# Will this change to a Trainium2 kernel pass its check?

The kernel runs 3 model parts in a row (beit, qwen317, starcoder3) on the 8 cores of one Trainium2 chip. It is written with Tile and Bass and kept as a source tree under src/, which a build step joins into one file. The check builds it, runs it in the instruction-level simulator with the race detector on, and compares the outputs with a reference. The source before the change passes.

## The change

~~~diff
--- a/src/beit/tail.py
+++ b/src/beit/tail.py
@@ -4,7 +4,7 @@
 from src.common.kit import ACT, ADD, MUL
 SEMS = ("t_p", "t_d", "t_a", "t_g", "y_sent")
 SUM = (1, 2, 5, 6, 7)
-REMOTE = ("y_in0", "y_in1", "ss_in0", "ss_in1", "y0_in0", "y0_in1")
+REMOTE = ("y_in0", "y_in1", "ss_in0", "ss_in1", "y0_in")
 LAND = (16, 16, 16, 32, 48)
 def reduce_pe(k, a):
     nc, s = k.nc.tensor, k.sem
@@ -66,8 +66,10 @@
     nc, s = k.nc.scalar, k.sem
     nc.wait_ge(s["t_p"], a + 8)
     nc.activation(k.sb("b_y0")[:, a, :], k.bank_bf(a % 2)[:, 0:128], ACT.Copy).then_inc(s["t_a"], 1)
-def rows_pool(k, a):
-    k.nc.gpsimd.wait_ge(k.sem["t_a"], a + 5)
-    out = k.y0_all[ORDER[a] * 128 : ORDER[a] * 128 + 128, :]
-    exchange.spread(k, out, k.sb("b_y0")[:, a, :], "R (j q) f -> S (R q) (j f)", f"y0_in{int(a >= EARLY)}", "sent", q=16)
+def rows_pool(k):
+    def place(a):
+        tile = k.y0_all[ORDER[a] * 128 : ORDER[a] * 128 + 128, :]
+        return lambda rank: tile[16 * rank : 16 * rank + 16, :].rearrange("q (j f) -> j q f", j=FT)
+    k.nc.gpsimd.wait_ge(k.sem["t_a"], 9)
+    exchange.to_first(k, [(place(a), k.sb("b_y0")[:, a, :]) for a in range(TILES)], "y0_in")
 
--- a/src/common/counts.py
+++ b/src/common/counts.py
@@ -1,4 +1,4 @@
-SEMS = ("root", "flip", "stat", "sent", "end1", "end2", "end3")
+SEMS = ("root", "flip", "stat", "sent", "first_sent", "end1", "end2", "end3")
 ROOT_LN1, ROOT_LN2, ROOT_QIN, ROOT_QK, ROOT_QMLP, ROOT_STAR = 0, 5, 6, 8, 10, 12
 STAT_LN1, STAT_LN2, STAT_QMLP, STAT_STAR = 0, 5, 6, 8
 
--- a/src/common/exchange.py
+++ b/src/common/exchange.py
@@ -1,16 +1,27 @@
-from src.common.kit import GROUP
+from concourse.replica_groups import get_dma_mask_from_physical, logical_to_physical_core_id
+from src.common.kit import CORES
 LANDED, SENT = 16, 16
+ENGINES = (16, 16, 16, 16, 8, 8, 8, 8)
+FIRST = sum(ENGINES)
 def spread(k, out, src, pattern, landed, sent, **sizes):
     k.nc.gpsimd.remote_dma_broadcast_einops(out, src, k.sem[landed], k.sem[sent], repeat=pattern, sizes=sizes or None)
 def scatter(k, out, src, pattern, landed, sent, **sizes):
     k.nc.gpsimd.remote_dma_broadcast_einops(out, src, k.sem[landed], k.sem[sent], rearrange=pattern, sizes=sizes or None)
-def broadcast(k, out, src, **word):
-    with k.tc.collective(replica_groups=GROUP, shared_outs=[out], sems=1) as cc:
-        (recv,) = cc.sems
-        inc = cc.remote_dma_broadcast_einops(out, src, remote_sem=recv, **word)
-        cc.wait_inc(recv, inc, acquire=[out])
-def gather(k, out, src, pattern, **sizes):
-    broadcast(k, out, src, repeat=pattern, sizes=sizes or None)
-def alltoall(k, out, src, pattern, **sizes):
-    broadcast(k, out, src, rearrange=pattern, sizes=sizes or None)
+def to_first(k, sends, landed):
+    for arm in k.nc.gpsimd.switch_core_id(n=128):
+        rank = arm.logical % CORES
+        first = logical_to_physical_core_id(arm.logical - rank, arm.node_id_4)
+        engines = get_dma_mask_from_physical(arm.pa.phys, first)
+        assert engines.bit_count() == ENGINES[rank], (arm, rank)
+        for out, src in sends:
+            k.nc.gpsimd.remote_dma(out(rank), src, k.sem[landed], k.sem["first_sent"], pid=first % CORES, routing_id=arm.pa.rid, dma_engine_mask=engines)
+def first_waits(k, engine, landed, count, sent=0):
+    for arm in engine.switch_core_id(n=128):
+        rank = arm.logical % CORES
+        if sent:
+            engine.wait_ge(k.sem["first_sent"], sent * ENGINES[rank])
+        if rank == 0:
+            engine.wait_ge(k.sem[landed], count * FIRST)
+        elif not sent:
+            engine.nop()
 
--- a/src/main.py
+++ b/src/main.py
@@ -47,6 +47,7 @@
         k.sem = sems.take(tc, LOCAL, REMOTE)
         used = [n for n in plan.tensors if n not in (*second.FIRST_USED, *third.FIRST_USED)]
         end1, end2, end3 = (k.sem[f"end{n}"] for n in (1, 2, 3))
+        rank = nc.sync.partition_id()
         with tc.tile_critical(name="attention", done={(end1, 1): k.memory(used)}):
             first.sp(k)
             first.pe(k)
@@ -60,7 +61,8 @@
             second.dve(k)
             second.pool(k)
         nc.sync.dma_start(out=outs[1][:, :], in_=k.y1_all[:, :])
-        nc.sync.dma_start(out=outs[0][:, :], in_=k.y0_all[:, :])
+        with tc.If(rank == 0):
+            nc.sync.dma_start(out=outs[0][:, :], in_=k.y0_all[:, :])
         with tc.tile_critical(name="last", done={(end3, 1): [*k.memory(third.USED), k.y2_all[:, :]]}):
             third.sp(k)
             third.pe(k)
--- a/src/sections/second.py
+++ b/src/sections/second.py
@@ -1,6 +1,6 @@
 from src.beit import tail as b_tail
 from src.beit.load import END as BEIT_END
-from src.common import mlp, stream
+from src.common import exchange, mlp, stream
 from src.qwen import load as q_load
 from src.qwen import mlp as q_mlp
 from src.star import load as s_load
@@ -66,8 +66,7 @@
     s_norm.norm_dve(k, 1)
     mlp.down_dve(k, S, 0)
 def pool(k):
-    for a in range(5):
-        b_tail.rows_pool(k, a)
+    b_tail.rows_pool(k)
     mlp.down_pool(k, Q, 0)
     s_norm.norm_pool(k, 0)
     mlp.down_pool(k, Q, 1)
@@ -83,7 +82,8 @@
     for name, count in (("m_ed", 7), ("m_ea", 7), ("f_p", 6)):
         sp.wait_ge(k.sem[name], count)
     sp.nop().then_inc(k.sem["end2"], 1)
-    for name, count in (("y0_in0", 32), ("y0_in1", 48), ("y1_in", 64)):
+    exchange.first_waits(k, sp, "y0_in", 5)
+    for name, count in (("y1_in", 64),):
         sp.wait_ge(k.sem[name], count)
     sp.nop().then_inc(k.sem["end2"], 1)
 
--- a/src/sections/third.py
+++ b/src/sections/third.py
@@ -3,7 +3,7 @@
 S = s_mlp.M
 FIRST_USED = ("s_y2",)
 USED = ("spread", "vecs2", "m_hid", "s_h_all", "s_wup", "s_wdown", "s_part", "s_recv", "s_res", "s_y2")
-SENDS = {"a_sent": 5, "h_sent": 4, "d_sent": 5, "y_sent": 4, "p_sent": 6, "sent": 19}
+SENDS = {"a_sent": 5, "h_sent": 4, "d_sent": 5, "y_sent": 4, "p_sent": 6, "sent": 14}
 def pe(k):
     s_mlp.up_pe(k, 3)
     s_mlp.up_pe(k, 4)
@@ -29,5 +29,6 @@
         sp.wait_ge(k.sem[f"y2_in{a}"], 48)
     for name, n in SENDS.items():
         sp.wait_ge(k.sem[name], n * exchange.SENT)
+    exchange.first_waits(k, sp, "y0_in", 5, sent=5)
     sp.nop().then_inc(k.sem["end3"], 1)
 
~~~

## Review

The change sends BEiT output rows to the first core alone, with a new semaphore first_sent and per-rank waits. This look asks how src/main.py places y0_all, takes semaphores and orders the output copies against the critical sections.

~~~text
$ cat -n src/main.py | sed -n '1,80p'
1	from concourse import mybir
2	from src.beit import attn as b_attn
3	from src.beit import fold as b_fold
4	from src.beit import ln1 as b_ln1
5	from src.beit import load as b_load
6	from src.beit import mlp as b_mlp
7	from src.beit import oproj as b_oproj
8	from src.beit import plan as b_plan
9	from src.beit import tail as b_tail
10	from src.common import arena, consts, counts, mlp, sems, stream
11	from src.common.kit import BF, Kit
12	from src.common.layout import CONSTS, W1
13	from src.qwen import attn as q_attn
14	from src.qwen import load as q_load
15	from src.qwen import oproj as q_oproj
16	from src.qwen import plan as q_plan
17	from src.qwen import qkv as q_qkv
18	from src.star import mlp as s_mlp
19	from src.star import norm as s_norm
20	from src.sections import first, second, third
21	from src.star import plan as s_plan
22	ALL = ("core_a", "core_b", "hbm")
23	def input_shard_spec():
24	    spec = {f"beit_w_{n}": (None, ALL) for n in ("q", "k", "v", "up")}
25	    spec |= {f"beit_b_{n}": (ALL,) for n in ("q", "k", "v", "up")}
26	    spec |= {"beit_pos_bias": (ALL, None), "beit_w_down": (ALL, None)}
27	    spec |= {f"qwen317_w_{n}": (None, ALL) for n in ("q", "k", "v", "gate", "up")}
28	    spec |= {f"qwen317_w_{n}": (ALL, None) for n in ("o", "down")}
29	    spec |= {"starcoder3_w_up": (None, ALL), "starcoder3_b_up": (ALL,), "starcoder3_w_down": (ALL, None)}
30	    return spec
31	LOCAL = [*stream.names(), *counts.SEMS, *consts.SEMS, *b_load.SEMS, *b_fold.SEMS, *b_ln1.SEMS, *b_attn.SEMS, *b_oproj.SEMS, *b_mlp.SEMS, *b_tail.SEMS,
32	         *q_load.SEMS, *q_qkv.SEMS, *q_attn.SEMS, *q_oproj.SEMS, *mlp.SEMS, *s_norm.SEMS, *s_mlp.SEMS]
33	REMOTE = [*b_attn.REMOTE, *b_oproj.REMOTE, *b_mlp.REMOTE, *b_tail.REMOTE, *q_oproj.REMOTE, *mlp.REMOTE, *s_norm.REMOTE, *s_mlp.REMOTE]
34	def tile_stack_beit_qwen317_starcoder3_kernel(tc, ins, outs):
35	    nc = tc.nc
36	    base = -(-nc.sbuf_base // 32) * 32
37	    with nc.sbuf_tensor([128, arena.SIZE], mybir.dt.uint8) as slab:
38	        plan = arena.Arena(nc, slab, base, arena.psum_tensor(nc))
39	        rows, end = arena.stack(CONSTS, *consts.rows())
40	        assert end <= W1, end
41	        for part in (rows, b_plan.plan(), q_plan.plan(), s_plan.plan()):
42	            plan.place(part)
43	        k = Kit(tc, ins, outs, plan)
44	        k.y0_all = nc.dram_tensor("y0_all", [640, 1024], BF)
45	        k.y1_all = nc.dram_tensor("y1_all", [256, 2048], BF)
46	        k.y2_all = nc.dram_tensor("y2_all", [256, 3072], BF)
47	        k.sem = sems.take(tc, LOCAL, REMOTE)
48	        used = [n for n in plan.tensors if n not in (*second.FIRST_USED, *third.FIRST_USED)]
49	        end1, end2, end3 = (k.sem[f"end{n}"] for n in (1, 2, 3))
50	        with tc.tile_critical(name="attention", done={(end1, 1): k.memory(used)}):
51	            first.sp(k)
52	            first.pe(k)
53	            first.act(k)
54	            first.dve(k)
55	            first.pool(k)
56	        with tc.tile_critical(name="hidden", done={(end2, 1): k.memory(second.USED), (end2, 2): [k.y0_all[:, :], k.y1_all[:, :]]}):
57	            second.sp(k)
58	            second.pe(k)
59	            second.act(k)
60	            second.dve(k)
61	            second.pool(k)
62	        nc.sync.dma_start(out=outs[1][:, :], in_=k.y1_all[:, :])
63	        nc.sync.dma_start(out=outs[0][:, :], in_=k.y0_all[:, :])
64	        with tc.tile_critical(name="last", done={(end3, 1): [*k.memory(third.USED), k.y2_all[:, :]]}):
65	            third.sp(k)
66	            third.pe(k)
67	            third.act(k)
68	            third.dve(k)
69	            third.pool(k)
70	        nc.sync.dma_start(out=outs[2][:, :], in_=k.y2_all[:, :])
~~~

Lines 56 and 63 show y0_all released at end2 value 2 and copied on sync between the hidden and last criticals. This look asks which rows each rank owns, how b_y0 is written, and in which order src/beit/tail.py handles its semaphores.

~~~text
$ cat -n src/beit/tail.py | sed -n '1,80p'
1	from src.beit.config import EARLY, FT, ORDER, TILES
2	from src.common import exchange, rows
3	from src.common.consts import column
4	from src.common.kit import ACT, ADD, MUL
5	SEMS = ("t_p", "t_d", "t_a", "t_g", "y_sent")
6	SUM = (1, 2, 5, 6, 7)
7	REMOTE = ("y_in0", "y_in1", "ss_in0", "ss_in1", "y0_in0", "y0_in1")
8	LAND = (16, 16, 16, 32, 48)
9	def reduce_pe(k, a):
10	    nc, s = k.nc.tensor, k.sem
11	    nc.wait_ge(s[f"d_in{min(a, EARLY)}"], LAND[a] if a < EARLY else LAND[TILES - 1])
12	    if a == 2:
13	        nc.wait_ge(s["d_ea"], TILES)
14	    if a > 2:
15	        nc.wait_ge(s["t_a"], a)
16	    for j in range(FT):
17	        mm = nc.matmul(bank(k, a)[:, j * 16 : (j + 1) * 16], k.sb("b_recv")[:, a, j * 128 : (j + 1) * 128], k.sb("pick")[:, 0:16], start=True, stop=True)
18	    mm.then_inc(s["t_p"], 1)
19	def bank(k, a):
20	    return k.bank((0, 1, 3, 4, 5)[a])
21	def reduce_dve(k, a):
22	    nc, s, tmp = k.nc.vector, k.sem, k.sb("b_ytmp")[:, a % 2, :, :]
23	    nc.wait_ge(s["t_p"], SUM[a])
24	    if a >= 2:
25	        nc.wait_ge(s["t_d"], 2 * a - 2)
26	    scale = k.sb("b_lsmT")[:].unsqueeze(2).to_broadcast([128, FT, 16])
27	    nc.tensor_tensor(tmp, bank(k, a)[:, 0:128].rearrange("p (j q) -> p j q", q=16), scale, MUL).then_inc(s["t_d"], 1)
28	    nc.wait_ge(s["t_d"], 2 * a + 1)
29	    nc.tensor_tensor(k.sb("b_y0T")[:, a, :], tmp.rearrange("p j q -> p (j q)"), k.sb("b_xbT")[:, a, :, :].rearrange("p j q -> p (j q)"), ADD).then_inc(s["t_d"], 1)
30	def square_act(k, a):
31	    nc, s = k.nc.scalar, k.sem
32	    nc.wait_ge(s["t_d"], 2 * a + 2)
33	    nc.activation(k.sb("b_ysq")[:, a, :], k.sb("b_y0T")[:, a, :], ACT.Square).then_inc(s["t_a"], 1)
34	def square_pe(k, a):
35	    nc, s = k.nc.tensor, k.sem
36	    nc.wait_ge(s["t_a"], a + 1)
37	    nc.wait_ge(s["d_ea" if a else "d_ed"], 3)
38	    for j in range(FT):
39	        mm = nc.matmul(k.bank(4 + a)[0:16, 0:1], k.sb("b_ysq")[:, a, j * 16 : (j + 1) * 16], k.sb("ones")[:, 0:1], start=j == 0, stop=j == FT - 1)
40	    mm.then_inc(s["t_p"], 1)
41	def square_out(k, a):
42	    nc, s = k.nc.scalar, k.sem
43	    nc.wait_ge(s["t_p"], a + 3)
44	    nc.activation(k.sb("q_ss")[:, a : a + 1], k.bank(4 + a)[0:16, 0:1], ACT.Copy).then_inc(s["t_a"], 1)
45	def gain_dve(k, a):
46	    nc, s = k.nc.vector, k.sem
47	    nc.wait_ge(s["t_d"], 2 * a + 2)
48	    out = k.sb("b_hg")[:, a, :].rearrange("p (n c) -> p n c", n=2)
49	    for n in range(2):
50	        op = nc.tensor_tensor(rows.tiles(out[:, n, :]), rows.tiles(k.sb("b_y0T")[:, a, :]), rows.each_token(column(k, "qwen317_g_a", 8 * n, 8), 8), MUL)
51	    op.then_inc(s["t_g"], 1)
52	def early_pool(k, a):
53	    k.nc.gpsimd.wait_ge(k.sem["t_g"], a + 1)
54	    exchange.spread(k, k.sb("q_h_all")[:, a, :, :], k.sb("b_hg")[:, a, :], "R p t -> S p R t", f"y_in{a}", "y_sent")
55	def square_pool(k, a):
56	    k.nc.gpsimd.wait_ge(k.sem["t_a"], a + 3)
57	    exchange.spread(k, k.sb("q_ss_all")[:, a : a + 1], k.sb("q_ss")[:, a : a + 1], "R q c -> S (R q) c", f"ss_in{a}", "y_sent")
58	def rows_pe(k, a):
59	    nc, s = k.nc.tensor, k.sem
60	    nc.wait_ge(s["t_d"], 2 * a + 2)
61	    nc.wait_ge(s["q_un"], 2)
62	    if a >= 2:
63	        nc.wait_ge(s["t_a"], a + 3)
64	    nc.transpose(k.bank_bf(a % 2)[:, 0:128], k.sb("b_y0T")[:, a, :], k.sb("ident")[:]).then_inc(s["t_p"], 1)
65	def rows_act(k, a):
66	    nc, s = k.nc.scalar, k.sem
67	    nc.wait_ge(s["t_p"], a + 8)
68	    nc.activation(k.sb("b_y0")[:, a, :], k.bank_bf(a % 2)[:, 0:128], ACT.Copy).then_inc(s["t_a"], 1)
69	def rows_pool(k, a):
70	    k.nc.gpsimd.wait_ge(k.sem["t_a"], a + 5)
71	    out = k.y0_all[ORDER[a] * 128 : ORDER[a] * 128 + 128, :]
72	    exchange.spread(k, out, k.sb("b_y0")[:, a, :], "R (j q) f -> S (R q) (j f)", f"y0_in{int(a >= EARLY)}", "sent", q=16)
~~~

This look asks what stands on the pe, act, dve and pool queues of the hidden section in src/sections/second.py.

~~~text
$ cat -n src/sections/second.py | sed -n '1,80p'
1	from src.beit import tail as b_tail
2	from src.beit.load import END as BEIT_END
3	from src.common import mlp, stream
4	from src.qwen import load as q_load
5	from src.qwen import mlp as q_mlp
6	from src.star import load as s_load
7	from src.star import mlp as s_mlp
8	from src.star import norm as s_norm
9	Q, S = q_mlp.M, s_mlp.M
10	FIRST_USED = ("q_recv", "q_y1T", "q_y1", "m_hid", "m_silu", "s_mom", "s_t", "s_h", "s_h_all", "s_wup", "s_wdown", "s_bd", "s_res", "s_part", "s_recv")
11	USED = (*FIRST_USED, "b_y0", "ident", "pick", "ones32", "twos32", "eps5", "eps6", "warm", "vecs2", "q_h2_all", "q_wgu", "q_wdown", "q_part", "q_x1T",
12	        "r_sq", "r_g", "r_tok", "r_rs")
13	def pe(k):
14	    for u in (0, 1, 2):
15	        q_mlp.up_pe(k, u)
16	    mlp.down_pe(k, Q, 0)
17	    q_mlp.up_pe(k, 3)
18	    s_norm.sum_pe(k, 0)
19	    q_mlp.up_pe(k, 4)
20	    s_norm.total_pe(k, 0)
21	    q_mlp.up_pe(k, 5)
22	    mlp.down_pe(k, Q, 1)
23	    s_norm.rows_pe(k, 0)
24	    s_mlp.up_pe(k, 0)
25	    s_mlp.up_pe(k, 1)
26	    s_norm.sum_pe(k, 1)
27	    s_mlp.up_pe(k, 2)
28	    s_norm.total_pe(k, 1)
29	    mlp.down_pe(k, S, 0)
30	    s_norm.rows_pe(k, 1)
31	def act(k):
32	    k.warm("Silu", 3)
33	    for u in (0, 1, 2):
34	        q_mlp.up_act(k, u)
35	    mlp.down_act(k, Q, 0)
36	    q_mlp.up_act(k, 3)
37	    s_norm.out_act(k, 0)
38	    q_mlp.up_act(k, 4)
39	    s_norm.root_act(k, 0)
40	    k.warm("Silu", 6)
41	    q_mlp.up_act(k, 5)
42	    mlp.down_act(k, Q, 1)
43	    s_norm.rows_act(k, 0)
44	    k.warm("Gelu_apprx_tanh", 4)
45	    for u in (0, 1):
46	        s_mlp.up_act(k, u)
47	    s_norm.out_act(k, 1)
48	    s_mlp.up_act(k, 2)
49	    s_norm.root_act(k, 1)
50	    k.warm("Gelu_apprx_tanh", 5)
51	    mlp.down_act(k, S, 0)
52	    s_norm.rows_act(k, 1)
53	def dve(k):
54	    for u in (0, 1, 2):
55	        q_mlp.up_dve(k, u)
56	    mlp.down_dve(k, Q, 0)
57	    q_mlp.up_dve(k, 3)
58	    s_norm.out_dve(k, 0)
59	    q_mlp.up_dve(k, 4)
60	    s_norm.moments_dve(k, 0)
61	    s_norm.norm_dve(k, 0)
62	    q_mlp.up_dve(k, 5)
63	    mlp.down_dve(k, Q, 1)
64	    s_norm.out_dve(k, 1)
65	    s_norm.moments_dve(k, 1)
66	    s_norm.norm_dve(k, 1)
67	    mlp.down_dve(k, S, 0)
68	def pool(k):
69	    for a in range(5):
70	        b_tail.rows_pool(k, a)
71	    mlp.down_pool(k, Q, 0)
72	    s_norm.norm_pool(k, 0)
73	    mlp.down_pool(k, Q, 1)
74	    s_norm.rows_pool(k, 0)
75	    s_mlp.bias_pool(k, 0)
76	    s_norm.norm_pool(k, 1)
77	    mlp.down_pool(k, S, 0)
78	    s_norm.rows_pool(k, 1)
79	    s_mlp.bias_pool(k, 1)
80	def sp(k):
~~~

In the pool list of src/sections/second.py, lines 69 to 70 show rows_pool ahead of the down and norm sends; tail.py line 70 waits on t_a. Hazards: b_y0 reuse, landed totals, queue blocking, and unwritten outs[0] elsewhere. The added wait in src/sections/third.py counts first_sent and y0_in before end3, so this look asks what that file orders ahead of it on sp, and which sends its table counts.

~~~text
$ cat -n src/sections/third.py | sed -n '1,40p'
1	from src.common import exchange, mlp
2	from src.star import mlp as s_mlp
3	S = s_mlp.M
4	FIRST_USED = ("s_y2",)
5	USED = ("spread", "vecs2", "m_hid", "s_h_all", "s_wup", "s_wdown", "s_part", "s_recv", "s_res", "s_y2")
6	SENDS = {"a_sent": 5, "h_sent": 4, "d_sent": 5, "y_sent": 4, "p_sent": 6, "sent": 19}
7	def pe(k):
8	    s_mlp.up_pe(k, 3)
9	    s_mlp.up_pe(k, 4)
10	    s_mlp.sum_pe(k, 0)
11	    s_mlp.up_pe(k, 5)
12	    mlp.down_pe(k, S, 1)
13	    s_mlp.sum_pe(k, 1)
14	def act(k):
15	    for u in (3, 4, 5):
16	        s_mlp.up_act(k, u)
17	    mlp.down_act(k, S, 1)
18	def dve(k):
19	    s_mlp.rows_dve(k, 0)
20	    mlp.down_dve(k, S, 1)
21	    s_mlp.rows_dve(k, 1)
22	def pool(k):
23	    s_mlp.rows_pool(k, 0)
24	    mlp.down_pool(k, S, 1)
25	    s_mlp.rows_pool(k, 1)
26	def sp(k):
27	    sp = k.nc.sync
28	    for a in range(2):
29	        sp.wait_ge(k.sem[f"y2_in{a}"], 48)
30	    for name, n in SENDS.items():
31	        sp.wait_ge(k.sem[name], n * exchange.SENT)
32	    sp.nop().then_inc(k.sem["end3"], 1)
~~~

The change removes GROUP, broadcast, gather and alltoall from exchange and adds a CORES import from kit. This look asks whether any place in src still calls the removed names, and where sent, y0_in and CORES occur.

~~~text
$ grep -rnE 'GROUP|gather|alltoall|exchange\.broadcast|\bCORES\b|"sent"|y0_in|y0_all|"b_y0"|rows_pool|import exchange' src
src/qwen/mlp.py:1:from src.common import exchange, stream
src/qwen/qkv.py:1:from src.common import exchange, stream
src/qwen/oproj.py:1:from src.common import exchange, rows, stream
src/qwen/oproj.py:74:    exchange.spread(k, k.sb("q_h2_all")[:, a, :, :], k.sb("q_h2T")[:, a, :], "R p c -> S p R c", f"h2_in{a}", "sent")
src/main.py:44:        k.y0_all = nc.dram_tensor("y0_all", [640, 1024], BF)
src/main.py:56:        with tc.tile_critical(name="hidden", done={(end2, 1): k.memory(second.USED), (end2, 2): [k.y0_all[:, :], k.y1_all[:, :]]}):
src/main.py:63:        nc.sync.dma_start(out=outs[0][:, :], in_=k.y0_all[:, :])
src/sections/third.py:1:from src.common import exchange, mlp
src/sections/third.py:6:SENDS = {"a_sent": 5, "h_sent": 4, "d_sent": 5, "y_sent": 4, "p_sent": 6, "sent": 19}
src/sections/third.py:23:    s_mlp.rows_pool(k, 0)
src/sections/third.py:25:    s_mlp.rows_pool(k, 1)
src/sections/second.py:11:USED = (*FIRST_USED, "b_y0", "ident", "pick", "ones32", "twos32", "eps5", "eps6", "warm", "vecs2", "q_h2_all", "q_wgu", "q_wdown", "q_part", "q_x1T",
src/sections/second.py:70:        b_tail.rows_pool(k, a)
src/sections/second.py:74:    s_norm.rows_pool(k, 0)
src/sections/second.py:78:    s_norm.rows_pool(k, 1)
src/sections/second.py:86:    for name, count in (("y0_in0", 32), ("y0_in1", 48), ("y1_in", 64)):
src/common/kit.py:8:CORES = 8
src/common/kit.py:9:GROUP = [list(range(CORES))]
src/common/mlp.py:1:from src.common import exchange, stream
src/common/counts.py:1:SEMS = ("root", "flip", "stat", "sent", "end1", "end2", "end3")
src/common/exchange.py:1:from src.common.kit import GROUP
src/common/exchange.py:8:    with k.tc.collective(replica_groups=GROUP, shared_outs=[out], sems=1) as cc:
src/common/exchange.py:12:def gather(k, out, src, pattern, **sizes):
src/common/exchange.py:14:def alltoall(k, out, src, pattern, **sizes):
src/beit/tail.py:2:from src.common import exchange, rows
src/beit/tail.py:7:REMOTE = ("y_in0", "y_in1", "ss_in0", "ss_in1", "y0_in0", "y0_in1")
src/beit/tail.py:68:    nc.activation(k.sb("b_y0")[:, a, :], k.bank_bf(a % 2)[:, 0:128], ACT.Copy).then_inc(s["t_a"], 1)
src/beit/tail.py:69:def rows_pool(k, a):
src/beit/tail.py:71:    out = k.y0_all[ORDER[a] * 128 : ORDER[a] * 128 + 128, :]
src/beit/tail.py:72:    exchange.spread(k, out, k.sb("b_y0")[:, a, :], "R (j q) f -> S (R q) (j f)", f"y0_in{int(a >= EARLY)}", "sent", q=16)
src/beit/plan.py:23:                      ("b_ytmp", (128, 2, 8, 16), F32), ("b_ysq", (128, 2, 128), BF), ("b_y0", (128, 5, 128), BF))
src/star/norm.py:1:from src.common import exchange, rows
src/star/norm.py:45:def rows_pool(k, a):
src/star/norm.py:49:        exchange.spread(k, out, k.sb("q_y1")[:, a, n * 128 : (n + 1) * 128], "R (j q) c -> S (R q) (j c)", "y1_in", "sent", q=16)
src/star/norm.py:81:    exchange.spread(k, k.sb("s_h_all")[:, a, :, :], k.sb("s_h")[:, a, :], "R p c -> S p R c", f"h3_in{a}", "sent")
src/star/mlp.py:1:from src.common import exchange, mlp, stream
src/star/mlp.py:57:def rows_pool(k, a):
src/star/mlp.py:61:        exchange.spread(k, out, k.sb("s_y2")[:, a, n, :], "R (j q) c -> S (R q) (j c)", f"y2_in{a}", "sent", q=16)
~~~

src/sections/third.py line 31 multiplies each count by SENT and only tail.py, second.py and main.py name y0_in and y0_all. src/beit/plan.py line 23 places b_y0 with shape 128 by 5 by 128. This look asks where it lies in the arena and which tensors share its bytes.

~~~text
$ cat -n src/beit/plan.py | sed -n '1,50p'
1	from src.common.arena import stack
2	from src.common.kit import BF, F32
3	from src.common.layout import ACTS, TAIL, W1
4	def plan():
5	    weights, _ = stack(W1, ("b_toep", (128, 2, 1152), BF), ("b_wqkv", (128, 3, 8, 128), BF), ("b_wo", (128, 8, 1024), BF),
6	                       ("b_wup", (128, 8, 512), BF), ("b_wdown", (128, 4, 1024), BF))
7	    folded, _ = stack(W1 + 35_328, ("b_wf", (128, 3, 8, 128), BF), ("b_bvb", (128, 128), F32), ("b_vrow", (1, 128), F32), ("b_one", (1, 128), F32),
8	                      ("b_kb", (128, 1), F32))
9	    weights2, _ = stack(ACTS + 40_960, ("b_p", (128, 3, 640), BF))
10	    packs, _ = stack(ACTS + 55_296, ("vec_rows0", (128, 128), BF), ("vec_rows1", (128, 128), BF), ("vec_rows2", (128, 128), BF))
11	    first, _ = stack(ACTS, ("b_x", (128, 5, 1024), BF), ("b_hT", (128, 8, 640), BF))
12	    attn, end = stack(ACTS + 20_480, ("b_qT", (128, 2, 640), BF), ("b_kT", (128, 640), BF), ("b_v", (128, 5, 128), BF),
13	                      ("b_pT", (128, 2, 640), BF), ("b_mix", (128, 5, 128), BF), ("b_gb", (128, 2, 8), BF), ("b_g32", (128, 8), F32))
14	    assert end <= ACTS + 30_720
15	    ring, _ = stack(ACTS + 30_720, ("b_h", (128, 5, 1024), BF))
16	    mlp, _ = stack(ACTS, ("b_h2T_all", (128, 8, 8, 80), BF), ("b_recv", (128, 5, 1024), BF), ("b_part", (128, 5, 1024), BF),
17	                   ("b_hidT", (128, 4, 640), BF), ("b_h2", (80, 1024), BF), ("b_h2T", (128, 8, 80), BF))
18	    keep, end = stack(ACTS + 40_960, ("b_x1", (80, 1024), F32), ("b_xb", (80, 1024), F32), ("b_bo", (80, 1024), BF),
19	                      ("b_lsa", (80, 1024), BF), ("b_mixo", (80, 1024), BF), ("b_mixT", (128, 8, 80), BF), ("b_bv", (128, 128), BF),
20	                      ("b_xown", (80, 1024), BF), ("b_bn", (128, 5, 2, 6), F32), ("b_mv", (128, 5, 2), F32), ("b_rs", (128, 5), F32),
21	                      ("b_nmax", (128, 10), F32), ("b_sum", (128, 10), F32), ("b_rec", (128, 10), F32), ("b_q8", (128, 1), F32),
22	                      ("b_bdl", (128, 8), F32), ("b_lsmT", (128, 8), F32), ("b_xbT", (128, 5, 8, 16), F32), ("b_y0T", (128, 5, 128), BF),
23	                      ("b_ytmp", (128, 2, 8, 16), F32), ("b_ysq", (128, 2, 128), BF), ("b_y0", (128, 5, 128), BF))
24	    assert end <= TAIL, end - ACTS
25	    return weights + weights2 + packs + folded + first + attn + ring + mlp + keep
~~~

b_y0 ends the keep stack above ACTS plus 40960, and line 24 of src/beit/plan.py asserts that the keep stack ends no higher than TAIL. This look asks which Qwen tensors the plan sets over the same bytes as b_y0.

~~~text
$ cat -n src/qwen/plan.py | sed -n '1,50p'
1	from src.common import mlp
2	from src.common.arena import stack
3	from src.common.kit import BF, F32
4	from src.common.layout import ACTS, TAIL, W1, W2
5	def plan():
6	    weights, end = stack(W2, ("q_wqkv", (128, 16, 512), BF), ("q_wo", (128, 2, 2048), BF), ("q_wgu", (128, 3, 2, 16, 256), BF), ("q_wdown", (128, 6, 2048), BF))
7	    assert end == ACTS
8	    early, end = stack(TAIL, ("q_ss", (16, 2), F32), ("q_ss_all", (128, 2), F32), ("q_cs", (128, 2, 2, 64), BF), ("q_gn", (128, 2, 128), BF))
9	    attn, end = stack(W1, ("q_tab", (128, 2, 4, 3, 64), F32), ("q_un", (128, 2, 512), F32), ("q_rope", (128, 2, 4, 3, 64), F32), ("q_junk", (128, 3, 128), BF),
10	                      ("q_qk", (128, 2, 3, 128), BF), ("q_qkT", (128, 2, 3, 128), BF), ("q_v", (128, 2, 128), BF), ("q_p", (128, 2, 2, 256), BF),
11	                      ("q_pT", (128, 2, 4, 128), BF), ("q_mixT", (128, 2, 2, 128), BF), ("q_small", (128, 64), F32))
12	    assert end <= W1 + 27_136, end - W1
13	    handed, _ = stack(W1 + 27_136, ("b_hg", (128, 2, 256), BF))
14	    recv, end = stack(W1 + 35_328, ("q_recv_o", (128, 2, 2048), BF))
15	    assert end == W2
16	    recv2, _ = stack(W2, ("q_recv", (128, 2, 2048), BF))
17	    wide, _ = stack(ACTS, ("q_h_all", (128, 2, 8, 256), BF), ("q_h2_all", (128, 2, 8, 256), BF))
18	    turned = stack(ACTS + 8_192, ("q_hT0", (128, 16, 128), BF))[0] + stack(ACTS + 30_720, ("q_hT1", (128, 16, 128), BF))[0]
19	    part, _ = stack(ACTS + 30_720, ("q_part", (128, 2, 2048), BF))
20	    acts, end = stack(ACTS + 40_960, ("q_x1T", (128, 2, 256), F32), ("q_h2T", (128, 2, 256), BF), ("q_y1T", (128, 2, 256), BF), ("q_y1", (128, 2, 256), BF),
21	                      *mlp.ROWS, ("r_sq", (128, 2, 256), F32), ("r_g", (128, 2, 384), F32), ("r_tok", (128, 2, 64), F32), ("r_rs", (128, 2, 16), F32),
22	                      ("s_mom", (128, 2, 48), F32), ("s_h", (128, 2, 384), BF))
23	    assert end <= ACTS + 58_880, end - ACTS
24	    return weights + early + attn + handed + recv + recv2 + wide + turned + part + acts
~~~

The arena stacks of src/beit/plan.py start from W1 or ACTS, some at an offset, and TAIL bounds the keep stack. This look asks which Starcoder tensors are placed over the bytes of b_y0.

~~~text
$ cat -n src/star/plan.py | sed -n '1,50p'
1	from src.common.arena import stack
2	from src.common.kit import BF, F32
3	from src.common.layout import ACTS, W1, W2
4	def plan():
5	    up, end = stack(W1, ("s_wup", (128, 24, 768), BF), ("s_bd", (128, 3, 128), BF), ("s_res", (128, 2, 3, 128), F32))
6	    assert end <= W2
7	    recv, end = stack(W2 + 8_192, ("s_recv", (128, 2, 3072), BF), ("s_y2", (128, 2, 3, 128), BF), ("s_t", (128, 2, 256), F32))
8	    assert end <= W2 + 24_576
9	    down, _ = stack(W2 + 24_576, ("s_wdown", (128, 6, 3072), BF))
10	    wide, end = stack(ACTS + 16_384, ("s_h_all", (128, 2, 8, 384), BF), ("s_part", (128, 2, 3072), BF))
11	    assert end == ACTS + 40_960
12	    return up + recv + down + wide
~~~

Offsets of b_y0 against its neighbours need the base values. This look asks what ACTS, TAIL and W1 are, how stack aligns, and how the semaphores are taken.

~~~text
$ grep -rnE '^(ACTS|TAIL|W1|CONSTS|ORDER|EARLY|FT|TILES|SIZE)|^ACTS|def stack|-\(-|end \+=|align|def take|semaphore|reuse|def memory|return ' src/common
src/common/kit.py:15:        return self.arena.tensors[name]
src/common/kit.py:16:    def memory(self, names):
src/common/kit.py:17:        return [*(self.sb(name)[:] for name in names), self.arena.psum[:]]
src/common/kit.py:19:        return self.arena.psum[:, b * 512 : (b + n) * 512]
src/common/kit.py:21:        return self.bank(b, n).bitcast(BF)
src/common/arena.py:3:SIZE = 212_832
src/common/arena.py:8:    return n
src/common/arena.py:17:def stack(offset, *rows):
src/common/arena.py:21:        offset += -(-nbytes(shape, dtype) // 32) * 32
src/common/arena.py:22:    return plan, offset
src/common/arena.py:24:    return nc.alloc_psum_tensor("psum_all", [128, 8 * 512], F32)
src/common/stream.py:3:    return [f"ring{n}" for n in range(RING)]
src/common/rows.py:4:    return mm
src/common/rows.py:6:    return t.rearrange("p (n q) -> p q n", q=16)
src/common/rows.py:8:    return t.rearrange("p (n q) -> p n q", q=16)
src/common/rows.py:10:    return t.unsqueeze(1).to_broadcast([128, n, 16])
src/common/rows.py:12:    return t.unsqueeze(2).to_broadcast([128, n, 16])
src/common/consts.py:14:    return [("ident", (128, 128), BF), ("flip", (128, 128), BF), ("pick", (128, 16), BF), ("spread", (128, 240), BF), ("ident32", (128, 128), F32), ("ones", (128, 128), BF),
src/common/consts.py:22:                return k.sb(f"vecs{p}")[:, at + j : at + j + n]
src/common/consts.py:45:    return k.bank_bf(PLACE[p][0])[:, PLACE[p][1] : PLACE[p][1] + WIDTH[p]]
src/common/layout.py:1:CONSTS = 0
src/common/layout.py:2:W1 = 3_328
src/common/layout.py:4:ACTS = W2 + 98_304
src/common/layout.py:5:TAIL = ACTS + 66_176
src/common/sems.py:2:def take(tc, local, remote):
src/common/sems.py:3:    sems = {name: tc.alloc_semaphore(name) for name in local}
src/common/sems.py:4:    sems |= {name: tc.alloc_semaphore(name, fresh=True) for name in remote}
src/common/sems.py:5:    return sems
~~~

Working the strides gives b_y0 at ACTS+64896 to 66176, the TAIL edge; Qwen acts end by 58880 and Starcoder wide at 40960, so no later plan entry shares it. This look asks whether the library's run function takes expected outputs per core, and how it treats cores that leave an output unwritten.

~~~text
$ grep -rnE 'output_shard|shard_spec|expected_outs|skip_check|sim_outs|check_cores|unshard|output_core' lib/concourse
(library or docs, not printed)
~~~

This look asks which cores' outputs the comparison in bass_test_utils.py covers.

~~~text
$ cat -n lib/concourse/bass_test_utils.py | sed -n '862,925p'
(library or docs, not printed)
~~~

The docstring at bass_test_utils.py lines 870 to 873 speaks, for runs on several cores, of equal outputs expected from each core, and lines 921 to 922 of outputs filled with 0xFF at the start where no initial_outs is given. Neither shows which comparison this check uses, so that stays open.

## Verdict

1. The change replaces five spreads of b_y0 to every core by five remote_dma sends to the first core; outs[0] is copied there alone.
2. Source readiness: the old waits were a+5 on t_a, the last being 9. The new pool wait is 9, still ahead of down_pool, so the later pool work waits for the same count; closed.
3. Source reuse: b_y0 lies at ACTS+64896 to ACTS+66176, where TAIL starts. Qwen acts end by ACTS+58880 and Starcoder's wide stack at ACTS+40960; closed for those plans.
4. Counts: sent loses five sends, 19-5=14. ENGINES sums to 4*16+4*8=96, so rank 0 waits for 5*96=480 on y0_in, the whole total if each engine raises it once. Likely closed; the masks were not read.
5. Order of the copy: end2 value 2 follows the y0_in wait on rank 0. Other ranks skip both wait and copy.
6. Values: b_y0 partition j*16+q goes to row 16*rank+q, column block j, as in the old pattern.
7. Open: whether three destination axes against two are accepted, and tc.If on a sync register.
8. Heaviest open risk: outs[0] stays unwritten on seven cores; a comparison of each core would then meet 0xFF bytes where no initial_outs is given, likely NaN. The guard looks deliberate, so the comparison likely reads the first core; passes weighs more.

Forecast: passes.

## The check

~~~text
tile_stack_beit_qwen317_starcoder3.py: 36 modules, 1655 lines
Relative error of output 0 in the simulator: 3.366e-03
Relative error of output 1 in the simulator: 4.791e-03
Relative error of output 2 in the simulator: 5.373e-03
1 passed
~~~

## What the pass rests on

The changed kernel passed with output 0 at an error of 3.366e-03, so the open shape and comparison questions did not make it fail. The y0_in wait on rank 0 now guards the copy. This look asks which wait and semaphore the y1 sends use, since y1_in would remain ahead of that copy.

~~~text
$ cat -n src/star/norm.py | sed -n '36,60p'
36	def total_pe(k, a):
37	    nc, s, tok = k.nc.tensor, k.sem, k.sb("r_tok")[:, a, :]
38	    nc.wait_ge(s["stat"], STAT_STAR + a + 1)
39	    nc.matmul(k.bank(3)[:, 256:288], k.sb("twos32")[:].to_broadcast([128, 128]), tok[:, 0:32], start=True, stop=False)
40	    nc.matmul(k.bank(3)[:, 256:288], k.sb("ones32")[:].to_broadcast([128, 128]), tok[:, 32:64], start=False, stop=True).then_inc(s["f_p"], 1)
41	def rows_act(k, a):
42	    nc, s = k.nc.scalar, k.sem
43	    nc.wait_ge(s["f_p"], 3 * a + 3)
44	    nc.activation(k.sb("q_y1")[:, a, :], k.bank_bf(2)[:, 0:256], ACT.Copy).then_inc(s["f_rows"], 1)
45	def rows_pool(k, a):
46	    k.nc.gpsimd.wait_ge(k.sem["f_rows"], a + 1)
47	    for n in range(2):
48	        out = k.y1_all[a * 128 : (a + 1) * 128, n * 1024 : (n + 1) * 1024]
49	        exchange.spread(k, out, k.sb("q_y1")[:, a, n * 128 : (n + 1) * 128], "R (j q) c -> S (R q) (j c)", "y1_in", "sent", q=16)
50	def moments_dve(k, a):
51	    nc, s, ps = k.nc.vector, k.sem, k.bank(3)
52	    mean, sq, var = (k.sb("s_mom")[:, a, n * 16 : (n + 1) * 16] for n in range(3))
53	    nc.wait_ge(s["f_p"], 3 * a + 2)
54	    nc.tensor_scalar(mean, ps[:, 256:272], 1.0 / D, 0.0, MUL, ADD).then_inc(s["f_d"], 1)
55	    nc.wait_ge(s["f_d"], 8 * a + 2)
56	    nc.tensor_tensor(sq, mean, mean, MUL).then_inc(s["f_d"], 1)
57	    nc.wait_ge(s["f_d"], 8 * a + 3)
58	    nc.scalar_tensor_tensor(var, ps[:, 272:288], 1.0 / D, sq, MUL, SUB).then_inc(s["f_d"], 1)
59	def root_act(k, a):
60	    nc, s = k.nc.scalar, k.sem
~~~

This look asks where the y0_in wait stands in src/sections/second.py relative to the second raise of end2.

~~~text
$ cat -n src/sections/second.py | sed -n '66,90p'
66	    s_norm.norm_dve(k, 1)
67	    mlp.down_dve(k, S, 0)
68	def pool(k):
69	    b_tail.rows_pool(k)
70	    mlp.down_pool(k, Q, 0)
71	    s_norm.norm_pool(k, 0)
72	    mlp.down_pool(k, Q, 1)
73	    s_norm.rows_pool(k, 0)
74	    s_mlp.bias_pool(k, 0)
75	    s_norm.norm_pool(k, 1)
76	    mlp.down_pool(k, S, 0)
77	    s_norm.rows_pool(k, 1)
78	    s_mlp.bias_pool(k, 1)
79	def sp(k):
80	    sp = k.nc.sync
81	    stream.issue(k, s_load.loads(k), BEIT_END + q_load.END - q_load.WQKV)
82	    for name, count in (("m_ed", 7), ("m_ea", 7), ("f_p", 6)):
83	        sp.wait_ge(k.sem[name], count)
84	    sp.nop().then_inc(k.sem["end2"], 1)
85	    exchange.first_waits(k, sp, "y0_in", 5)
86	    for name, count in (("y1_in", 64),):
87	        sp.wait_ge(k.sem[name], count)
88	    sp.nop().then_inc(k.sem["end2"], 1)
~~~

Lines 84 to 88 of src/sections/second.py place the y0_in wait between the two raises of end2, and norm.py line 49 gives the y1 sends their own semaphore y1_in. The patch removes line 85 alone. The question is whether the race detector then finds the copy of y0_all unordered against other cores' sends.

Line 85 of src/sections/second.py makes sync on rank 0 wait until y0_in reaches 480, that is 5 sends times 96, before end2 takes the value that releases the copy of y0_all to outs[0]. Without it that copy is ordered behind y1_in, which other sends raise, and the remaining y0_in wait in src/sections/third.py comes too late for it. The copy should then be a data race on rank 0 between its read of y0_all and the remote writes of the rows.

~~~diff
--- a/src/sections/second.py
+++ b/src/sections/second.py
@@ -82,7 +82,6 @@
     for name, count in (("m_ed", 7), ("m_ea", 7), ("f_p", 6)):
         sp.wait_ge(k.sem[name], count)
     sp.nop().then_inc(k.sem["end2"], 1)
-    exchange.first_waits(k, sp, "y0_in", 5)
     for name, count in (("y1_in", 64),):
         sp.wait_ge(k.sem[name], count)
     sp.nop().then_inc(k.sem["end2"], 1)
~~~

The build likely succeeds and the run stops with a RaceCondition on y0_all on the first core, between the sync copy to outs[0] and a remote_dma write; wrong values are less likely, since the rows land early.

~~~text
tile_stack_beit_qwen317_starcoder3.py: 36 modules, 1654 lines
E   concourse.bass_interp.WorkerRaceCondition: Worker process crashed during simulation: 1 (exit code 1)
E   Worker 1 raised bass_rust.RaceCondition: Multi-core race on y0_all: prior op issued by core 0, current op issued by core 0 (detected on core 0)
E   READ(y0_all) without proper synchronization with prior op WRITE(y0_all) that updates y0_in to 16, but this READ only waited on y0_in >= 0. The current op is SDMA packets on HWDGE queue of SP (qSPDynamicHW) engines 0,1,2,3,4,5,6,7,8,9,10,11,12,13,14,15 (#63 on engine 0).
E   Prior Instruction I-2769 :  PL RemoteDMAHostgenTriggerAnt out=[dt.bfloat16@y0_all_set+393216:[[128, 8], [1024, 16], [1, 128]]] in=[dt.bfloat16@timed_kernel/b_y0_161_set:[[640, 128], [1, 128]]] local_sem_update=SyncUpdate(sync_type='semaphore', id=111, ant_name='first_sent', update_mode='sem-add-imm', update_value=16, update_reg=None) dma_engine_masks=[65535] alu_ops=[0] n_srcs=[1] n_dsts=[1] dst_core_ids=[4] dst_routing_ids=[0] dst_write_sems=[213] dst_write_sem_names=['y0_in'] src_core_ids=[256] src_read_sems=[256] src_read_sem_names=['']  layer=timed_kernel
E   Current Instruction I-3550 :  SP DMACopy wait:S[end2]>=2 out=[dt.bfloat16@out_0_set:[[20480, 32], [1, 20480]]] in=[dt.bfloat16@y0_all_set:[[20480, 32], [1, 20480]]] queue=qSPDynamicHW mode=Copy oob_is_err=True cce_op=AluOpType.bypass single_packet=False ant_dge_precooked=False  update:S[DMAHW0_88]+=16 layer=timed_kernel
E   Prior WRITE AP: PhysicalAccessPattern(ap=[[128, 8], [1024, 16], [1, 128]], offset=393216, dtype=dt.bfloat16, dynamic_ap_info=None, memref='y0_all', memsetref='y0_all_set', shape_register=None, bass_ap=None)
E   Current READ AP: PhysicalAccessPattern(ap=[[20480, 32], [1, 20480]], offset=0, dtype=dt.bfloat16, dynamic_ap_info=None, memref='y0_all', memsetref='y0_all_set', shape_register=None, bass_ap=None)
E   Shadow view of prior WRITE:1376
E   Shadow view of current READ:2049
E   Prior Instruction Traceback:
E     File "test_sim_stack_beit_qwen317_starcoder3.py", line 1161, in test_tile_stack_beit_qwen317_starcoder3
E       _rtest()
E     File "test_sim_stack_beit_qwen317_starcoder3.py", line 867, in test_tile_stack_beit_qwen317_starcoder3
E       _ret = tile_stack_beit_qwen317_starcoder3_kernel(tc, ins, outs)
E     File "src/main.py:62, in tile_stack_beit_qwen317_starcoder3_kernel
E       sections_second__pool(k)
E     File "src/sections/second.py:69, in sections_second__pool
E       beit_tail__rows_pool(k)
E     File "src/beit/tail.py:74, in beit_tail__rows_pool
E       common_exchange__to_first(k, [(place(a), k.sb("b_y0")[:, a, :]) for a in range(beit_config__TILES)], "y0_in")
E     File "src/common/exchange.py:17, in common_exchange__to_first
E       k.nc.gpsimd.remote_dma(out(rank), src, k.sem[landed], k.sem["first_sent"], pid=first % common_kit__CORES, routing_id=arm.pa.rid, dma_engine_mask=engines)
E   Current Instruction Traceback:
E     File "test_sim_stack_beit_qwen317_starcoder3.py", line 1161, in test_tile_stack_beit_qwen317_starcoder3
E       _rtest()
E     File "test_sim_stack_beit_qwen317_starcoder3.py", line 867, in test_tile_stack_beit_qwen317_starcoder3
E       _ret = tile_stack_beit_qwen317_starcoder3_kernel(tc, ins, outs)
E     File "src/main.py:65, in tile_stack_beit_qwen317_starcoder3_kernel
E       nc.sync.dma_start(out=outs[0][:, :], in_=k.y0_all[:, :])
E   caused by RuntimeError: in instruction I-3550: OpDebugInfo(OpDebugInfoData { op_name: None, tensorizer_id: None, filename: Some("tile_stack_beit_qwen317_starcoder3.py"), lineno: Some(1647), bass_funcname: Some("tile_stack_beit_qwen317_starcoder3_kernel"), kernel_name: Some("test_tile_stack_beit_qwen317_starcoder3:timed_kernel"), 
1 failed
~~~

## Why

In src/sections/second.py, sync on rank 0 waits for y0_in to reach 480 (5 sends times FIRST, 96) before the second raise of end2, which releases the copy of y0_all to outs[0] in src/main.py. With that wait removed and the one on y1_in kept, the run ended in a RaceCondition on core 0: the copy waited for end2 >= 2 but only for y0_in >= 0, against core 0's own remote_dma write that updates y0_in to 16. The runs do not isolate the t_a wait of 9, the first_sent wait in src/sections/third.py or the tc.If guard of the copy.

In both passing versions, the copy of y0_all to outs[0] followed an end2 raise that came after waits on the landing semaphores of its rows; with the y0_in wait gone and y1_in's kept, it raced.

Read before the verdict: src/main.py:1-80, src/beit/tail.py:1-80, src/sections/second.py:1-80, src/sections/third.py:1-40, src/beit/plan.py:1-50, src/qwen/plan.py:1-50, src/star/plan.py:1-50, lib/concourse/bass_test_utils.py:862-925.
